# Will this change to a Trainium2 kernel pass its check?

The kernel runs 3 model parts in a row (unet, rnnt, qwen05) on the 8 cores of one Trainium2 chip. It is written with Tile and Bass and kept as a source tree under src/, which a build step joins into one file. The check builds it, runs it in the instruction-level simulator with the race detector on, and compares the outputs with a reference. The source before the change passes.

## The change

~~~diff
--- a/src/common/groupnorm.py
+++ b/src/common/groupnorm.py
@@ -4,7 +4,7 @@
 def stats(k, s, parts, t):
     for i, part in enumerate(parts):
         s.dve.up(k.nc.vector.bn_stats(out=t.stats[:, i, :], in_=part))
-def run(k, s, parts, outs, t, gain, bias, func, pair, fill, pending=None):
+def run(k, s, parts, outs, t, gain, bias, func, bank, pending=None):
     nc, v, w, dve = k.nc, k.nc.vector, t.w, s.dve
     def then(inst):
         dve.wait(dve, dve.up(inst))
@@ -14,11 +14,8 @@
         then(v.tensor_add(w[:, 0:1], w[:, 0:1], pending))
     n = dve.up(v.scalar_tensor_tensor(out=w[:, 1:2], in0=w[:, 0:1], scalar=w[:, 0:1], in1=w[:, 1:2], op0=ALU.mult, op1=ALU.add))
     s.pe.wait(dve, n)
-    ps = pair[0:80, 1, 0:2]
+    ps = k.arena.banks(bank)[0:80, 0:2]
     dve.wait(s.pe, s.pe.up(nc.tensor.matmul(ps, lhsT=k.c.groups[:], rhs=w[:, 0:2], start=True, stop=True)))
-    for _ in range(fill[1]):
-        mm = nc.tensor.matmul(pair[:, 0, 0 : fill[0].shape[1]], lhsT=k.c.ident[:], rhs=fill[0], start=True, stop=True)
-    s.pe.up(mm)
     then(v.tensor_tensor(out=w[:, 2:4], in0=ps, in1=k.c.zero_eps[:], op=ALU.add))
     n = dve.up(v.scalar_tensor_tensor(out=w[:, 6:7], in0=w[:, 2:3], scalar=w[:, 2:3], in1=w[:, 3:4], op0=ALU.mult, op1=ALU.subtract, reverse1=True))
     s.pool.wait(dve, n)
--- a/src/schedule.py
+++ b/src/schedule.py
@@ -21,7 +21,7 @@
             qwen_tables.fixed(k, q)
         elif stage == "conv2":
             send(unet_load.third(k, u) + qwen_load.vectors(k, q))
-        elif stage == "norm3":
+        elif stage == "heads":
             qwen_tables.loaded(k, q)
         elif stage == "project":
             send(rnnt_load.first(k, r) + rnnt_load.second(k, r))
--- a/src/unet/config.py
+++ b/src/unet/config.py
@@ -6,6 +6,6 @@
 HEAD = 64
 LAST = 512
 MINE = 96
-FILL = (22, 32, 16)
+FILL = (18, 26, 20)
 GAINS = ("g_r1", "b_r1", "b_c1c", "time", "g_r2", "b_r2", "b_c2c", "g_at", "b_at", "b_o")
 
--- a/src/unet/layer.py
+++ b/src/unet/layer.py
@@ -15,10 +15,10 @@
     during("conv2")
     norms.third(k, p, pairs[1])
     k.table("Exp")
-    during("norm3")
     project.run(k, p)
     during("project")
     heads.run(k, p)
+    during("heads")
     leave.run(k, p)
     leave.send(k, p)
 
--- a/src/unet/norms.py
+++ b/src/unet/norms.py
@@ -10,28 +10,33 @@
 def banks(pair):
     return [pair[0:80, b, 0 : cf.HALF] for b in range(2)]
 def fill(k, p, n):
-    return k.arena.pairs[3], (p.xs[:].rearrange("p n c -> p (n c)"), cf.FILL[n])
+    bank = k.arena.banks(6)
+    with order.section(k, pe=[p.xs, k.c.ident, k.arena.pairs[3]]) as s:
+        for _ in range(cf.FILL[n]):
+            mm = k.nc.tensor.matmul(bank[:, 0:480], lhsT=k.c.ident[:], rhs=p.xs[:].rearrange("p n c -> p (n c)"), start=True, stop=True)
+        s.pe.up(mm)
 def send(k, p, n):
     for t, out in enumerate(p.every[n % 2]):
         k.x.gather(out[:], p.h[t :: cf.KT, :], "R p t -> S (R p) t")
+    fill(k, p, n)
 def open_section(k, p, source, turned=()):
-    small = [*p.norm, k.arena.pairs[3], k.c.groups, k.c.zero_eps, k.c.ident, p.xs]
+    small = [*p.norm, k.arena.pairs[3], k.c.groups, k.c.zero_eps]
     return order.section(k, pe=[*small, *turned], dve=[*small, *source], pool=[p.w, k.c.neg_half], act=[p.w, *source])
 def first(k, p):
     pair = k.arena.pairs[0]
     ps = turn.view(pair[:, 0, :], 80, cf.T)
-    with open_section(k, p, [pair, p.pend], [p.rows]) as s:
+    with open_section(k, p, [pair, p.pend], [p.rows, k.c.ident]) as s:
         groupnorm.stats(k, s, halves(ps), p)
         s.dve.wait(s.dve, columns.to_columns(k, s, p.cols[:], p.rows[:], 7))
         s.dve.up(k.nc.vector.tensor_add(p.pend[:], p.col["b_c1c"], p.col["time"]))
-        groupnorm.run(k, s, halves(ps), halves(p.h), p, p.col["g_r1"], p.col["b_r1"], ACTF.Silu, *fill(k, p, 0))
+        groupnorm.run(k, s, halves(ps), halves(p.h), p, p.col["g_r1"], p.col["b_r1"], ACTF.Silu, 7)
     send(k, p, 0)
     with order.section(k, dve=[pair, p.x]) as s:
         s.dve.up(k.nc.vector.tensor_copy(p.x[:], ps))
 def second(k, p, pair):
     with open_section(k, p, [pair, p.pend]) as s:
         groupnorm.stats(k, s, banks(pair), p)
-        groupnorm.run(k, s, banks(pair), halves(p.h), p, p.col["g_r2"], p.col["b_r2"], ACTF.Silu, *fill(k, p, 1), pending=p.pend[:])
+        groupnorm.run(k, s, banks(pair), halves(p.h), p, p.col["g_r2"], p.col["b_r2"], ACTF.Silu, 7, pending=p.pend[:])
     send(k, p, 1)
 def third(k, p, pair):
     with open_section(k, p, [p.x, pair, p.res]) as s:
@@ -39,7 +44,7 @@
             s.dve.up(k.nc.vector.scalar_tensor_tensor(out=part, in0=conv, scalar=p.col["b_c2c"], in1=part, op0=ALU.add, op1=ALU.add))
         s.dve.own()
         groupnorm.stats(k, s, halves(p.x), p)
-        groupnorm.run(k, s, halves(p.x), halves(p.h), p, p.col["g_at"], p.col["b_at"], ACTF.Identity, *fill(k, p, 2))
+        groupnorm.run(k, s, halves(p.x), halves(p.h), p, p.col["g_at"], p.col["b_at"], ACTF.Identity, 7)
         s.act.up(k.nc.scalar.activation(
             out=p.res[:].rearrange("c r (n s) -> c n r s", s=16), in_=p.x[:].rearrange("c (n r s) -> c n r s", n=6, s=16),
             func=ACTF.Identity, bias=p.col["b_o"], scale=1.0))
~~~

## Review

The change moves the filler matmuls out of groupnorm.run into a separate section in src/unet/norms.py and moves the qwen_tables.loaded hook from norm3 to heads. Which files does src/ hold?

~~~text
$ wc -l src/*
    1 src/NAME
  206 src/build.py
   45 src/common/arena.py
   64 src/common/attend.py
    6 src/common/columns.py
   23 src/common/consts.py
   19 src/common/exchange.py
   34 src/common/groupnorm.py
   22 src/common/kernel.py
    7 src/common/matmul.py
   31 src/common/order.py
    3 src/common/roots.py
   29 src/common/stream.py
    9 src/common/turn.py
    6 src/main.py
   13 src/qwen05/columns.py
   12 src/qwen05/config.py
   12 src/qwen05/down.py
    5 src/qwen05/finish.py
   16 src/qwen05/fold.py
   24 src/qwen05/heads.py
   53 src/qwen05/layer.py
   29 src/qwen05/load.py
   17 src/qwen05/mixed.py
   44 src/qwen05/norm.py
   49 src/qwen05/plan.py
   28 src/qwen05/project.py
   37 src/qwen05/tables.py
   22 src/qwen05/up.py
   12 src/rnnt/config.py
   20 src/rnnt/down.py
   19 src/rnnt/drive.py
   11 src/rnnt/first.py
   16 src/rnnt/layer.py
   19 src/rnnt/load.py
   46 src/rnnt/lstm.py
   32 src/rnnt/plan.py
   24 src/rnnt/project.py
   26 src/rnnt/up.py
   51 src/schedule.py
   18 src/shards.py
   10 src/unet/config.py
   14 src/unet/conv.py
    6 src/unet/enter.py
   18 src/unet/heads.py
   23 src/unet/layer.py
   22 src/unet/leave.py
   24 src/unet/load.py
   48 src/unet/norms.py
   37 src/unet/plan.py
   50 src/unet/project.py
 1412 total
~~~

The listing names src/common/order.py, which likely defines order.section. How does a section order its engines, its tiles and its waits?

~~~text
$ cat -n src/common/order.py | sed -n '1,31p'
1	from contextlib import contextmanager
2	class Line:
3	    def __init__(self, tc, engine, name):
4	        self.engine, self.sem, self.n = engine, tc.alloc_semaphore(name), 0
5	    def up(self, inst):
6	        inst.then_inc(self.sem, 1)
7	        self.n += 1
8	        return self.n
9	    def wait(self, other, n):
10	        if n > 0:
11	            self.engine.wait_ge(other.sem, n)
12	    def own(self):
13	        self.wait(self, self.n)
14	class Lines:
15	    def __init__(self, tc):
16	        nc = tc.nc
17	        self.pe, self.act, self.dve = Line(tc, nc.tensor, "pe"), Line(tc, nc.scalar, "act"), Line(tc, nc.vector, "dve")
18	        self.pool = Line(tc, nc.gpsimd, "pool")
19	        self.early = []
20	    def finished(self, line, n, *tensors):
21	        self.early.append((line, n, tensors))
22	@contextmanager
23	def section(k, **uses):
24	    done, lines = {}, k.lines
25	    lines.early = []
26	    for name in uses:
27	        getattr(lines, name).n = 0
28	    with k.tc.tile_critical(done=done):
29	        yield lines
30	        for line, n, tensors in [(getattr(lines, e), getattr(lines, e).n, t) for e, t in uses.items()] + lines.early:
31	            done.setdefault((line.sem, n), []).extend(t[:] for t in tensors)
~~~

The listing names src/common/arena.py, which likely defines k.arena.pairs and k.arena.banks. Which memory does each name return?

~~~text
$ cat -n src/common/arena.py | sed -n '1,45p'
1	from concourse import mybir
2	F32, BF16 = mybir.dt.float32, mybir.dt.bfloat16
3	BYTES = {F32: 4, BF16: 2}
4	BANK = 512
5	KB = 1024
6	SIZE = 207 * KB
7	REGIONS = {
8	    "consts": (0, 1.75),
9	    "tables": (1.75, 12.5),
10	    "unet weights": (12.5, 27.5),
11	    "rnnt rows": (12.5, 15.25),
12	    "qwen first": (15.25, 22.5),
13	    "rnnt weights": (27.5, 109),
14	    "unet gathers": (54, 62),
15	    "unet convs": (62, 67),
16	    "qwen weights 1": (27.5, 70.5),
17	    "qwen work": (70.75, 141.5),
18	    "unet work": (109, 145.5),
19	    "rnnt work": (109, 141.5),
20	    "rnnt vectors": (145.5, 151.5),
21	    "rnnt slots": (141.5, 151.75),
22	    "unet slots": (151.75, 161.75),
23	    "qwen weights 0": (162, 205),
24	    "qwen slots": (162, 190),
25	}
26	class Arena:
27	    def __init__(self, tc):
28	        self.nc = tc.nc
29	        self.slab = self.nc.alloc_sbuf_tensor("arena", [128, SIZE], mybir.dt.uint8)
30	        self.base = self.nc.sbuf_base - SIZE
31	        self.pairs = [self.nc.alloc_psum_tensor(f"banks{i}", [128, 2, BANK], F32) for i in range(4)]
32	    def banks(self, n):
33	        return self.pairs[n // 2][:, n % 2, :]
34	    def region(self, name):
35	        return Region(self, *(int(kb * KB) for kb in REGIONS[name]))
36	class Region:
37	    def __init__(self, arena, at, end):
38	        self.arena, self.at, self.end = arena, at, end
39	    def __call__(self, name, shape, dtype):
40	        size = BYTES[dtype]
41	        for n in shape[1:]:
42	            size *= n
43	        at, self.at = self.at, self.at + -(-size // 32) * 32
44	        assert at % 32 == 0 and self.at <= self.end, (name, self.at / KB, self.end / KB)
45	        return self.arena.nc.alloc_sbuf_tensor_at(name, list(shape), dtype, offset=self.arena.base + at)
~~~

Sections run under k.tc.tile_critical with a done map of semaphore counts and tensors, with counts restarted at 0; banks 6 and 7 are both halves of pairs[3]. The hook that moves is qwen_tables.loaded. In src/qwen05/tables.py, which tiles, engines and banks does loaded touch?

~~~text
$ cat -n src/qwen05/tables.py | sed -n '1,37p'
1	from concourse import mybir
2	from src.common import columns
3	from src.common import order
4	from src.common.arena import BF16
5	from src.qwen05 import config as cf
6	ALU = mybir.AluOpType
7	def fixed(k, p):
8	    g = k.nc.gpsimd
9	    with order.section(k, pool=[p.mask, p.perm, p.fold, k.c.ident, k.c.ident32, p.same]) as s:
10	        s.pool.up(g.memset(p.mask[:], 0.0))
11	        for b in range(4):
12	            s.pool.up(g.tensor_copy(p.perm[:, b * 32 : b * 32 + 32], k.c.ident[:, (b ^ 1) * 32 : (b ^ 1) * 32 + 32]))
13	        s.pool.up(g.memset(p.fold[:], 0.0))
14	        s.pool.up(g.tensor_copy(p.same[:], k.c.ident32[:, 0:16]))
15	        s.pool.own()
16	        for r in range(1, 8):
17	            s.pool.up(g.tensor_tensor(out=p.same[:], in0=p.same[:], in1=k.c.ident32[:, 16 * r : 16 * r + 16], op=ALU.add))
18	            s.pool.own()
19	        s.pool.up(g.affine_select(out=p.mask[:], in_=p.mask[:], pattern=[[-1, 128]], compare_op=ALU.is_ge, fill=cf.MASKED, base=0, channel_multiplier=1))
20	        for i in range(2):
21	            s.pool.up(g.tensor_copy(p.fold[:, i, 16 * i : 16 * i + 16], p.same[:]))
22	def loaded(k, p):
23	    nc, v, pairs = k.nc, k.nc.vector, k.arena.pairs
24	    dve = [p.cols, *p.angles, *p.angles4, p.cos, p.sin, *pairs[2:]]
25	    with order.section(k, pe=[p.rows, k.c.ident, *p.angles4, *pairs[2:]], dve=dve) as s:
26	        s.dve.wait(s.dve, columns.to_columns(k, s, p.cols[:], p.rows[:], 7))
27	        for i in (0, 2):
28	            s.dve.up(v.tensor_scalar_mul(p.cols[:, i : i + 1], p.cols[:, i : i + 1], 0.125))
29	        for n, (src, wide, out, signs) in enumerate(((p.angles[0], p.angles4[0], p.cos, (1, 1)), (p.angles[1], p.angles4[1], p.sin, (-1, 1)))):
30	            for b in range(4):
31	                count = s.dve.up(v.tensor_scalar_mul(wide[:, :, b, :], src[:], float(signs[b % 2])))
32	            s.pe.wait(s.dve, count)
33	            ps = k.arena.banks(5 + n).bitcast(BF16)
34	            for i in range(4):
35	                mm = nc.tensor.transpose(ps[:, i * 128 : i * 128 + 128], wide[:, i, :, :].rearrange("p b c -> p (b c)"), k.c.ident[:])
36	            s.dve.wait(s.pe, s.pe.up(mm))
37	            s.dve.up(v.tensor_copy(out[:], ps[:, 0:512]))
~~~

The change may have these hazards: rows, cols, angles, cos and sin read after an overwrite once loaded moves; bank 6 or 7 shared with heads, leave or project; semaphore counts of the new PE section. In src/qwen05/plan.py, in which regions do rows, cols, angles, angles4, cos and sin lie?

~~~text
$ cat -n src/qwen05/plan.py | sed -n '1,49p'
1	from src.common.arena import BF16, F32
2	from src.qwen05 import config as cf
3	class Weights:
4	    def __init__(self, k, i):
5	        put = k.arena.region(f"qwen weights {i}")
6	        self.layer = i
7	        self.q, self.k, self.v = (put(f"q{i}_w{n}", [128, 7, 128], BF16) for n in "qkv")
8	        self.o = put(f"q{i}_wo", [128, 7, cf.C], BF16)
9	        self.gate, self.up = put(f"q{i}_wg", [128, 7, cf.HID], BF16), put(f"q{i}_wu", [128, 7, cf.HID], BF16)
10	        self.down = put(f"q{i}_wd", [128, 5, cf.C], BF16)
11	class Half:
12	    def __init__(self, put, first, slots, g):
13	        self.g, self.tiles = g, (2 * g, 2 * g + 1)
14	        name = lambda n: f"q{'ab'[g]}_{n}"
15	        self.x, self.h = put(name("x"), [cf.ROWS, cf.C], F32), put(name("h"), [cf.ROWS, cf.C], BF16)
16	        self.sq, self.norm = put(name("sq"), [cf.ROWS, cf.C], BF16), put(name("norm"), [cf.ROWS, 8], F32)
17	        self.hrows = [first(name(f"hrows{t}"), [128, cf.C], BF16) for t in range(2)]
18	        self.ht = put(name("ht"), [128, 7, cf.HALF], BF16)
19	        self.raw = [put(name(f"raw{i}"), [128, cf.HALF], BF16) for i in range(2)]
20	        self.t1 = [put(name(f"t1{i}"), [128, cf.HALF], BF16) for i in range(2)]
21	        self.t2 = [put(name(f"t2{i}"), [128, cf.HALF], BF16) for i in range(2)]
22	        self.q, self.k = put(name("q"), [128, cf.HALF], BF16), put(name("k"), [128, cf.HALF], BF16)
23	        self.v = put(name("v"), [128, 2, 128], BF16)
24	        self.soft = put(name("soft"), [128, 4, 4], F32)
25	        self.mix = [put(name(f"mix{t}"), [128, 128], BF16) for t in range(2)]
26	        self.mixes, self.mixt = put(name("mixes"), [cf.ROWS, 8, 128], BF16), put(name("mixt"), [128, 7, cf.ROWS], BF16)
27	        self.hid = put(name("hid"), [128, 5, cf.HALF], BF16)
28	        self.part = [put(name(f"part{t}"), [128, cf.C], BF16) for t in range(2)]
29	        self.parts = [put(name(f"parts{t}"), [128, cf.C], BF16) for t in range(2)]
30	        self.slots = slots(name("slots"), [cf.ROWS, 8, cf.C], BF16)
31	        self.shared = [*self.hrows, self.mixes, *self.parts, self.slots]
32	class Plan:
33	    def __init__(self, k):
34	        put = k.arena.region("tables")
35	        self.mask, self.perm = put("q_mask", [128, 128], BF16), put("q_perm", [128, 128], BF16)
36	        self.same, self.fold = put("q_same", [128, 16], F32), put("q_fold", [128, 2, cf.ROWS], BF16)
37	        self.cos, self.sin = put("q_cos", [128, cf.T], BF16), put("q_sin", [128, cf.T], BF16)
38	        self.gains = put("q_gains", [cf.ROWS, 4, cf.C], BF16)
39	        self.bv = put("q_bv", [128, 2, 128], BF16)
40	        self.rows, self.cols = put("q_rows", [4, 128], BF16), put("q_cols", [128, 4], F32)
41	        put = k.arena.region("qwen work")
42	        self.angles = [put(f"q_angle{i}", [128, 4, 32], BF16) for i in range(2)]
43	        self.angles4 = [put(f"q_angle4{i}", [128, 4, 4, 32], BF16) for i in range(2)]
44	        self.p = [put(f"q_p{i}", [128, 512], BF16) for i in range(2)]
45	        self.pt = [put(f"q_pt{i}", [128, 512], BF16) for i in range(2)]
46	        self.sg = [put(f"q_sg{i}", [128, cf.HALF], F32) for i in range(2)]
47	        first, slots = k.arena.region("qwen first"), k.arena.region("qwen slots")
48	        self.halves = [Half(put, first, slots, g) for g in range(2)]
49	        self.shared = [t for h in self.halves for t in h.shared]
~~~

angles start at 70.75 KB in qwen work, inside rnnt weights from 27.5 to 109 KB, and the project hook sends rnnt loads before the moved loaded. In src/rnnt/load.py, which tensors do first and second fill?

~~~text
$ cat -n src/rnnt/load.py | sed -n '1,19p'
1	from src.common.stream import Load, whole
2	from src.rnnt.config import VECTORS
3	def matrix(w, source):
4	    rows = source[:, :].rearrange("(k p) c -> k p c", p=128)
5	    return [Load(w, w[:, t, :], rows[t]) for t in range(w.shape[1])]
6	def first(k, p):
7	    ins, loads, at = k.group("rnnt_"), [], 0
8	    for name, n in VECTORS:
9	        loads.append(Load(p.rows, p.rows[at : at + n, :], ins[name][:].rearrange("(m p) -> m p", p=128)))
10	        at += n
11	    for i, n in enumerate(("b_o", "b_mdown")):
12	        loads.append(Load(p.bias, p.bias[:, i, :], ins[n][:].partition_broadcast(64)))
13	    loads += [whole(t, ins[n][:, :]) for t, n in zip(p.hc, ("h0", "c0"))]
14	    return loads + matrix(p.w_in, ins["w_in"])
15	def second(k, p):
16	    return matrix(p.w_back, k.group("rnnt_")["w_back"])
17	def third(k, p):
18	    ins = k.group("rnnt_")
19	    return [x for w, n in ((p.w_o, "w_o"), (p.w_up, "w_mup"), (p.w_down, "w_mdown")) for x in matrix(w, ins[n])]
~~~

The loads name tensors of the rnnt plan. In src/rnnt/plan.py, which offsets do the weights take, and which reach 70.75 KB to 73.25 KB?

~~~text
$ cat -n src/rnnt/plan.py | sed -n '1,32p'
1	from src.common.arena import BF16, F32
2	from src.rnnt.config import VECTORS
3	COUNT = sum(n for _, n in VECTORS)
4	class Plan:
5	    def __init__(self, k):
6	        put = k.arena.region("rnnt weights")
7	        self.w_in, self.w_back = put("r_win", [128, 5, 2560], BF16), put("r_wback", [128, 5, 2560], BF16)
8	        self.w_o = put("r_wo", [128, 5, 640], BF16)
9	        self.w_up, self.w_down = put("r_wup", [128, 5, 1280], BF16), put("r_wdown", [128, 10, 640], BF16)
10	        put = k.arena.region("rnnt vectors")
11	        self.rows, self.cols = put("r_rows", [COUNT, 128], BF16), put("r_cols", [128, COUNT], F32)
12	        self.bias = put("r_bias", [64, 2, 640], BF16)
13	        self.hc = [put("r_h0", [16, 640], BF16), put("r_c0", [16, 640], BF16)]
14	        put = k.arena.region("rnnt rows")
15	        self.yrows, self.yout = put("r_yrows", [64, 640], BF16), put("r_yout", [64, 640], BF16)
16	        put = k.arena.region("rnnt work")
17	        self.state0, self.cell = put("r_state0", [128, 80], BF16), put("r_cell", [128, 80], F32)
18	        self.drive = put("r_drive", [128, 4, 20, 16], F32)
19	        self.sig, self.sigo = put("r_sig", [128, 160], F32), put("r_sigo", [128, 80], F32)
20	        self.cand, self.out = put("r_cand", [128, 80], F32), put("r_out", [128, 80], F32)
21	        self.fc, self.ig = put("r_fc", [128, 80], F32), put("r_ig", [128, 80], F32)
22	        self.trail = put("r_trail", [128, 5, 64], BF16)
23	        self.xb, self.x1 = put("r_xb", [64, 2, 320], F32), put("r_x1", [64, 2, 320], F32)
24	        self.stats, self.mv, self.w = put("r_stats", [64, 2, 6], F32), put("r_mv", [64, 2], F32), put("r_w", [64, 4], F32)
25	        self.hn, self.h = put("r_hn", [64, 640], BF16), put("r_h", [128, 5, 64], BF16)
26	        self.hid = put("r_hid", [128, 10, 64], BF16)
27	        self.slots = k.arena.region("rnnt slots")("r_slots", [64, 8, 640], BF16)
28	        self.shared = [self.slots]
29	        at, self.col = 0, {}
30	        for name, n in VECTORS:
31	            self.col[name] = self.cols[:, at : at + n]
32	            at += n
~~~

w_in takes 5*2560*2 B = 25 KB from 27.5 KB, so w_back runs from 52.5 to 77.5 KB over angles at 70.75 to 71.25 KB and angles4 up to 73.25 KB. The loads go through k.stream.send. In src/common/stream.py, on which queue and with which waits are they issued?

~~~text
$ cat -n src/common/stream.py | sed -n '1,29p'
1	from typing import NamedTuple
2	RING = 12
3	class Load(NamedTuple):
4	    tensor: object
5	    out: object
6	    source: object
7	def whole(tensor, source):
8	    return Load(tensor, tensor[:], source)
9	class Stream:
10	    def __init__(self, k):
11	        self.tc, self.queue = k.tc, k.nc.sync
12	        self.ring = [k.tc.alloc_semaphore(f"load{i}") for i in range(RING)]
13	        self.gate, self.opened, self.turn = k.tc.alloc_semaphore("gate"), 0, 0
14	    def open(self, inst):
15	        inst.then_inc(self.gate, 1)
16	        self.opened += 1
17	    def send(self, loads):
18	        done, counts = {}, {}
19	        with self.tc.tile_critical(done=done):
20	            if self.opened:
21	                self.queue.wait_ge(self.gate, self.opened)
22	            for load in loads:
23	                sem = self.ring[self.turn % RING]
24	                self.turn += 1
25	                if counts.get(sem):
26	                    self.queue.wait_ge(sem, counts[sem])
27	                self.queue.dma_start(out=load.out, in_=load.source).then_inc(sem, 16)
28	                counts[sem] = counts.get(sem, 0) + 16
29	                done.setdefault((sem, counts[sem]), []).append(load.tensor[:])
~~~

Where do the library stubs speak of overlapping tensors placed by alloc_sbuf_tensor_at, or of another tensor's bytes?

~~~text
$ grep -rnE 'alloc_sbuf_tensor_at|another tensor|overlapping tensor|stale read|overwritten by' lib/concourse
(library or docs, not printed)
~~~

Which pages in docs/ speak of tensors at the same offset, and of the check that reports a read of another tensor's bytes?

~~~text
$ grep -rnE 'alloc_sbuf_tensor_at|another tensor|overlap.*tensor|same (bytes|memory|addresses)|done=' docs
(library or docs, not printed)
~~~

The grep in docs/ pointed to docs/trainium-docs/programming-models/02-tile.md. Its line 154 covers two tensors that alloc_sbuf_tensor_at put on common bytes under different names (a self-built SBTensorHandle does not count): away from section bodies and at their edges, Tile orders their uses as if they were overlapping uses of a single tensor. How does done make the loads of w_back finish before a later read of angles?

~~~text
$ cat -n docs/trainium-docs/programming-models/02-tile.md | sed -n '134,166p'
(library or docs, not printed)
~~~

The grep in lib/concourse pointed to lib/concourse/bass_interp_rust.pyi line 462 for a simulator check on unwritten bytes and another tensor's bytes. What exactly does that check raise on?

~~~text
$ cat -n lib/concourse/bass_interp_rust.pyi | sed -n '452,475p'
(library or docs, not printed)
~~~

By the stub, this check is on by default and raises where a read meets bytes that were never written or that a different tensor wrote last. By 02-tile.md, aliases are ordered at the edges of sections, and later code that depends on a section's use of a tile listed in done waits for its value, so loaded likely waits for w_back. Does the check report a read of angles under w_back?

## Verdict

1. The change gives the filler matmuls a PE section of their own and runs qwen_tables.loaded after heads.run, not before project.run.
2. Filler: its section lists p.xs, k.c.ident and pairs[3] at its pe count, so Tile orders bank 6 against later users. The statistics matmul stays in bank 7 and DVE waits for its count (groupnorm.py line 18). order.py line 27 restarts the count at 0. No hazard found.
3. Memory: qwen work starts at 70.75 KB, so angles take 70.75 to 71.25 KB. w_in takes 27.5 to 52.5 KB, w_back 52.5 to 77.5 KB; its row tile 3 takes 67.5 to 72.5 KB, over angles.
4. Before, loaded read angles ahead of the project hook, which sends rnnt_load.second (schedule.py lines 24 to 27). Now that send comes first.
5. Tile orders these aliases at the edges of sections and the load is listed in done (stream.py line 29), so this is likely no race: tables.py line 31 waits, then reads angles bytes last written through r_wback. The simulator's read check, on by default, raises on that. Loaded would also overwrite w_back through angles4, but the read comes first.

Forecast: bad read.

## The check

~~~text
tile_stack_unet_rnnt_qwen05.py: 49 modules, 1258 lines
E   concourse.bass_interp.WorkerFailure: Worker process crashed during simulation: 2 (exit code 1), 3 (exit code 1), 4 (exit code 1), 5 (exit code 1), 6 (exit code 1), 7 (exit code 1), 8 (exit code 1)
E   Worker 2 raised RuntimeError: Attempt to read data for sbuf tensor timed_kernel/q_angle0_205 (id: 107) accessed memory that's potentially conflicting with
E     - timed_kernel/r_wback_165 (debug: Some(OpDebugInfo(OpDebugInfoData { op_name: None, tensorizer_id: None, filename: Some("tile_stack_unet_rnnt_qwen05.py"), lineno: Some(48), bass_funcname: Some("common_arena__Region.__call__"), kernel_name: Some("test_tile_stack_unet_rnnt_qwen05:timed_kernel"), 
E    [len(self.mem_ids) = 184]
E   caused by RuntimeError: in instruction I-1105: OpDebugInfo(OpDebugInfoData { op_name: None, tensorizer_id: None, filename: Some("tile_stack_unet_rnnt_qwen05.py"), lineno: Some(640), bass_funcname: Some("qwen05_tables__loaded"), kernel_name: Some("test_tile_stack_unet_rnnt_qwen05:timed_kernel"), 
E   (The other workers' errors are in this exception's `raised`, and on stderr.)
1 failed
~~~

## Finding the cause

The check named q_angle0 and r_wback in qwen05_tables__loaded, as the forecast said. One cure sends rnnt_load.second after loaded in the heads stage. Which queues and tiles does src/unet/leave.py use behind that send?

~~~text
$ cat -n src/unet/leave.py | sed -n '1,22p'
1	from src.common import matmul
2	from src.common import order
3	from src.common import turn
4	from src.unet import config as cf
5	def run(k, p):
6	    nc, banks, pairs = k.nc, k.arena.banks, k.arena.pairs
7	    pe, n = [p.mixes, p.mix2, p.mixt, p.wo, p.y, k.c.ident, *pairs[:2]], cf.MINE
8	    with order.section(k, pe=pe, dve=[p.mixt, p.resid, p.y, p.yrows, *pairs[:2]]) as s:
9	        pairs_of_heads = [p.mixes[:, 2 * r : 2 * r + 2, :].rearrange("t r d -> t (r d)") for r in range(4)]
10	        s.dve.wait(s.pe, s.pe.up(turn.blocks(k, banks(0), [*pairs_of_heads, p.mix2[:]], n)))
11	        s.pe.wait(s.dve, s.dve.up(nc.vector.tensor_copy(p.mixt[:].rearrange("p r t -> p (r t)"), turn.view(banks(0), 128, 5 * n))))
12	        for m in range(5):
13	            mm = matmul.accumulate(k, banks(2)[:, m * n : m * n + n], ((p.wo[:, r, m * 128 : m * 128 + 128], p.mixt[:, r, :]) for r in range(5)))
14	        s.dve.wait(s.pe, s.pe.up(mm))
15	        flat = "p m t -> p (m t)"
16	        done = s.dve.up(nc.vector.tensor_add(p.y[:].rearrange(flat), banks(2)[:, 0 : 5 * n], p.resid[:].rearrange(flat)))
17	        s.finished(s.dve, done, p.y)
18	        s.pe.wait(s.dve, done)
19	        s.dve.wait(s.pe, s.pe.up(turn.blocks(k, banks(1), [p.y[:, m, :] for m in range(5)], 128)))
20	        s.dve.up(nc.vector.tensor_copy(p.yrows[:], turn.view(banks(1), n, cf.C)))
21	def send(k, p):
22	    k.x.gather(p.slots[:], p.yrows[:], "R t c -> S t R c", hold=True)
~~~

Which lines in src/ open the stream gate, so that a send in the heads stage waits for an increment already issued?

~~~text
$ grep -rnE 'stream\.open|\.gate\b|stream\.send|sync\.dma_start|dma_start' src
src/qwen05/plan.py:9:        self.gate, self.up = put(f"q{i}_wg", [128, 7, cf.HID], BF16), put(f"q{i}_wu", [128, 7, cf.HID], BF16)
src/qwen05/up.py:9:    with order.section(k, pe=[w.gate, w.up, h.ht, *pairs], act=[*pairs, *p.sg], dve=[*pairs, *p.sg, h.hid]) as s:
src/qwen05/up.py:12:            for b, wt in enumerate((w.gate, w.up)):
src/qwen05/up.py:14:                    k.stream.open(nc.tensor.matmul(ps[0:n, 0, 0 : cf.HALF], lhsT=wt[:, 0, lo : lo + n], rhs=h.ht[:, 0, :], start=True, stop=False))
src/qwen05/load.py:16:    loads = [whole(t, ins[n][i].rearrange(TILES, p=128)) for t, n in ((w.gate, "w_gate"), (w.up, "w_up"))]
src/schedule.py:17:    send = k.stream.send
src/common/stream.py:13:        self.gate, self.opened, self.turn = k.tc.alloc_semaphore("gate"), 0, 0
src/common/stream.py:15:        inst.then_inc(self.gate, 1)
src/common/stream.py:21:                self.queue.wait_ge(self.gate, self.opened)
src/common/stream.py:27:                self.queue.dma_start(out=load.out, in_=load.source).then_inc(sem, 16)
src/common/kernel.py:22:            self.nc.sync.dma_start(out=rows[n], in_=slots[i * 16 : i * 16 + 16, :, :])
src/rnnt/lstm.py:22:        k.stream.open(preload(k, p, 0))
src/unet/project.py:28:                        k.stream.open(mm)
src/unet/conv.py:13:                    k.stream.open(mm)
src/unet/norms.py:53:    k.nc.sync.dma_start(out=p.resid[:], in_=p.resid_d[:, :].rearrange("(k p) t -> p k t", p=128))
~~~

The send would come after heads, where a wait_inc may hold other instructions. Where does lib/concourse/tile.py describe wait_inc?

~~~text
$ grep -rnE 'def wait_inc|block_collective' lib/concourse/tile.py
(library or docs, not printed)
~~~

src/unet/leave.py uses one section on PE and DVE and one gather, and the gate is opened in conv, project, lstm and up. The grep pointed to lib/concourse/tile.py line 727. Which instructions does an unexecuted wait_inc hold?

~~~text
$ cat -n lib/concourse/tile.py | sed -n '727,790p'
(library or docs, not printed)
~~~

Does the check pass with rnnt_load.second sent behind loaded?

The message names q_angle0, read in qwen05_tables__loaded, as conflicting with r_wback. In src/common/arena.py qwen work starts at 70.75 KB, where q_angle0 takes 256 B. In src/rnnt/plan.py w_in takes 25 KB from 27.5 KB, so w_back runs from 52.5 to 77.5 KB and its row tile 3, from 67.5 to 72.5 KB, covers q_angle0. The change to src/schedule.py moved loaded from stage norm3 to stage heads. Stage project therefore sends rnnt_load.second first, and tables.py line 31 then reads bytes last written through r_wback. The patch leaves loaded in stage heads and sends w_back only behind it; rnnt_load.first stays in stage project.

~~~diff
--- a/src/schedule.py
+++ b/src/schedule.py
@@ -23,8 +23,9 @@
             send(unet_load.third(k, u) + qwen_load.vectors(k, q))
         elif stage == "heads":
             qwen_tables.loaded(k, q)
+            send(rnnt_load.second(k, r))
         elif stage == "project":
-            send(rnnt_load.first(k, r) + rnnt_load.second(k, r))
+            send(rnnt_load.first(k, r))
     def in_qwen(i, stage):
         if i == 0 and stage == "columns":
             rnnt_layer.send(k, r)
~~~

The check likely passes: loaded reads angles and angles4 before the loads of w_back write over them, Tile orders these aliases in that order, and the gate that the new send waits for is opened earlier in project.run.

~~~text
tile_stack_unet_rnnt_qwen05.py: 49 modules, 1259 lines
Relative error of output 0 in the simulator: 2.677e-03
Relative error of output 1 in the simulator: 3.647e-03
Relative error of output 2 in the simulator: 4.148e-03
1 passed
~~~

The fix was run again with one part left out at a time (lines of the changed kernel):
- src/schedule.py:26: needed; without it: E   concourse.bass_interp.WorkerFailure: Worker process crashed during simulation: 1 (exit code 1), 2 (exit code 1), 3 (exit code 1), 4 (exit code 1), 5 (exit code 1), 7 (exit code 1), 8 (exit code 1)
- src/schedule.py:27: needed; without it: E   concourse.bass_interp.WorkerFailure: Worker process crashed during simulation: 1 (exit code 1), 2 (exit code 1), 3 (exit code 1), 4 (exit code 1), 5 (exit code 1), 6 (exit code 1), 8 (exit code 1)

## Why

In src/schedule.py the change moved qwen_tables.loaded from stage norm3 to stage heads, behind stage project, whose send holds rnnt_load.second. By src/common/arena.py and the two plans, q_angle0 starts at 70.75 KB and r_wback occupies 52.5 to 77.5 KB. The send of w_back thus stood ahead of the multiply at src/qwen05/tables.py line 31, which reads angles; the failing run reports a read of q_angle0 in qwen05_tables__loaded as potentially conflicting with r_wback. The patch kept loaded in heads and the separate filler section, moved the send of w_back directly behind loaded, and the check passed. With either edit left out, workers crashed, but those printed lines name no tensor.

In these runs, the kernel passed when loaded stood before the one send of w_back, whose bytes cover angles, and failed at q_angle0 when that send stood before loaded.

Read before the verdict: src/common/order.py:1-31, src/common/arena.py:1-45, src/qwen05/tables.py:1-37, src/qwen05/plan.py:1-49, src/rnnt/load.py:1-19, src/rnnt/plan.py:1-32, src/common/stream.py:1-29, docs/trainium-docs/programming-models/02-tile.md:134-166, lib/concourse/bass_interp_rust.pyi:452-475.
